# Will this change to a Trainium2 kernel pass its check?

The kernel runs 3 model parts in a row (sdxl, openelm, qwen317) on the 8 cores of one Trainium2 chip. It is written with Tile and Bass and kept as a source tree under src/, which a build step joins into one file. The check builds it, runs it in the instruction-level simulator with the race detector on, and compares the outputs with a reference. The source before the change passes.

## The change

~~~diff
--- a/src/qwen317/ffn.py
+++ b/src/qwen317/ffn.py
@@ -28,7 +28,7 @@
         for i in range(KT):
             pe.wait(*ready[i])
             for ps, w in zip(banks[2 * a:2 * a + 2], ("q_wg", "q_wu")):
-                inst = pe.eng.matmul(ps[:, 0:HALF], t["q_hT"][:, i, :], t[w][:, i, cols], start=i == 0, stop=i == KT - 1)
+                inst = pe.eng.matmul(ps[:, 0:HALF], t["q_hT"][:, i, :], t[f"{w}{i // 8}"][:, i % 8, cols], start=i == 0, stop=i == KT - 1)
         counts.append(pe.did(inst))
     def hidden(a):
         cols = slice(HALF * a, HALF * a + HALF)
@@ -71,9 +71,9 @@
         s.seal(s.act, s.dve)
         warm(s, 5, "q_ffn")
         paced(s, 7, "q_ffn")
-        s.touch(t.bank("q_ffn", "spare"), "q_wg", "q_wu")
+        s.touch(t.bank("q_ffn", "spare"), "q_wg0", "q_wu0", "q_wg1")
         down(s, *up(s, gains(s)))
-        s.finished(s.pe, t["q_hT"], t["q_wg"], t["q_wu"], t["q_hn"], t["q_hid"], t["q_wdn0"], t["q_wdn1"], t["ident"])
+        s.finished(s.pe, t["q_hT"], t["q_wg0"], t["q_wg1"], t["q_wu0"], t["q_wu1"], t["q_hn"], t["q_hid"], t["q_wdn0"], t["q_wdn1"], t["ident"])
         others = k.pair[0], k.pair[2], k.pair[3]
         s.finished(s.act, t["q_hR"], t["q_hT"], t["vecs1"], t["q_sil"], t["epsc"], *others)
         s.finished(s.dve, t["q_hR"], t["q_hT"], t["vecs1"], t["q_sil"], t["q_hn"], t["q_hid"], *others)
--- a/src/qwen317/loads.py
+++ b/src/qwen317/loads.py
@@ -4,8 +4,8 @@
     out = {}
     for i in range(2):
         for n in ("gate", "up"):
-            w, dst = runs(ins["qwen317_w_" + n], 4, 4), t["q_w" + n[0]][:].rearrange("p (g j) n -> p g j n", j=4)
-            for j, load in enumerate(by_row(t["q_w" + n[0]], dst[:, 2 * i:2 * i + 2], w[:, 2 * i:2 * i + 2])):
+            w, dst = runs(ins["qwen317_w_" + n], 4, 4), t[f"q_w{n[0]}{i}"]
+            for j, load in enumerate(by_row(dst, dst[:].rearrange("p (g j) n -> p g j n", j=4), w[:, 2 * i:2 * i + 2])):
                 out[f"q_{n}{4 * i + j}"] = [load]
     w = ins["qwen317_w_down"].rearrange("(a p b) n -> a p b n", a=2, b=3)
     for a in range(2):
--- a/src/qwen317/plan.py
+++ b/src/qwen317/plan.py
@@ -5,8 +5,8 @@
     "q_sum": [("sums", (2, 3), ()), ("spare", (4,), ())],
 }
 REGIONS = [
-    ("q_wg", 0, [128, 16, 768], BF16, "s_rs", "q_ffn"),
-    ("q_wu", 24576, [128, 16, 768], BF16, "e_ag", "q_ffn"),
+    *((f"q_wg{i}", 12288 * i, [128, 8, 768], BF16, "s_rs", "q_ffn") for i in range(2)),
+    *((f"q_wu{i}", 24576 + 12288 * i, [128, 8, 768], BF16, "e_ag", "q_ffn") for i in range(2)),
     *((f"q_wdn{a}", 105472 + 12288 * a, [128, 3, 2048], BF16, "e_ag", "q_ffn") for a in range(2)),
     ("pickQ", 211136, [128, 64], F32, "s_ffn", "q_sum"),
     ("q_hR", 147456, [128, 8, 192], BF16, "q_ag", "q_ffn"),
--- a/src/schedule.py
+++ b/src/schedule.py
@@ -32,14 +32,13 @@
             send_next()
             with section(k, "sums") as s:
                 consts.make_sums(s)
-        stream.go("gate0", sent=["opS0a", "opS0b", "opS0c", "opS1a", "opS1b", "ckvS"])
+        stream.go("gate0", "gate1", sent=["opS0a", "opS0b", "opS0c", "opS1a", "opS1b", "ckvS"])
         cross_kv.halves(k)
         rows.first(k)
         cross.exchange_rows(k)
         cross.run(k)
-        stream.go("gate1", "up0", sent=["h2Sa", "h2Sb"])
+        stream.go("up0", "up1", sent=["h2Sa", "h2Sb"])
         cross.exchange_sums(k)
-        stream.go("up1", sent=["coS0", "coS1"])
         rows.last(k)
         ffn.gather(k)
         setup.burst(k, "small_tables", k.pool, tables.small_loads(k))
~~~

## Review

The change splits the tiles q_wg and q_wu into halves and moves gate1 and up1 to earlier points in src/schedule.py. In what order do the sections and the stream.go calls stand in src/schedule.py before the change?

~~~text
$ cat -n src/schedule.py | sed -n '1,68p'
1	from src.common import consts, setup
2	from src.common.order import section
3	from src.common.stream import Stream
4	from src.openelm import attn as e_attn, ffn as e_ffn, hand_over, loads as e_loads, plan as e_plan, qkv as e_qkv, tables
5	from src.qwen317 import ffn as q_ffn, intake as q_intake, loads as q_loads, plan as q_plan
6	from src.sdxl import attn, cross, cross_kv, ffn, loads as s_loads, plan as s_plan, qkv, rows
7	STEPS = ["setup", "s_self", "s_ckv", "s_mix", "s_oproj", "s_cq", "s_rows", "s_ag", "s_ffn", "s_rs", "e_in", "e_kv", "e_attn", "e_ag", "e_ffn", "e_rs",
8	         "q_in", "q_ag", "q_ffn", "q_rs", "q_sum", "end"]
9	def plan(k):
10	    for table in (consts.REGIONS, s_plan.REGIONS, e_plan.REGIONS, q_plan.REGIONS):
11	        k.t.place_all(table)
12	    for table in (s_plan.BANKS, e_plan.BANKS, q_plan.BANKS):
13	        k.t.plan_banks(table)
14	    return Stream(k, s_loads.loads(k) | e_loads.loads(k) | q_loads.loads(k))
15	def q(what, a, b):
16	    return [f"q_{what}{i}" for i in range(a, b)]
17	def run(k):
18	    stream = plan(k)
19	    with k.tc.manual_schedule():
20	        setup.load_first(k)
21	        stream.go("x", "qkv")
22	        with section(k, "constants") as s:
23	            consts.make(s)
24	        stream.go("ckv", "wo")
25	        setup.load_rows(k)
26	        stream.go("wcq", "wco")
27	        qkv.run(k)
28	        qkv.exchange(k)
29	        with attn.exchange(k) as send_next:
30	            setup.load(k)
31	            attn.run(k)
32	            send_next()
33	            with section(k, "sums") as s:
34	                consts.make_sums(s)
35	        stream.go("gate0", sent=["opS0a", "opS0b", "opS0c", "opS1a", "opS1b", "ckvS"])
36	        cross_kv.halves(k)
37	        rows.first(k)
38	        cross.exchange_rows(k)
39	        cross.run(k)
40	        stream.go("gate1", "up0", sent=["h2Sa", "h2Sb"])
41	        cross.exchange_sums(k)
42	        stream.go("up1", sent=["coS0", "coS1"])
43	        rows.last(k)
44	        ffn.gather(k)
45	        setup.burst(k, "small_tables", k.pool, tables.small_loads(k))
46	        stream.go("down0", "down1", "e_qkv", "e_wo0", "e_wo1", "e_gate", sent=["h3Sab"])
47	        ffn.run(k)
48	        ffn.exchange(k)
49	        hand_over.finish(k)
50	        stream.go("e_wo2", "e_up", *q("gate", 0, 1), sent=["rsS0", "rsS1", "rsS2", "rsS3a", "rsS3b"])
51	        with e_qkv.exchange(k):
52	            hand_over.run(k)
53	        stream.go("e_down", *q("gate", 1, 3), sent=["e_kvS"])
54	        hand_over.own_out(k)
55	        hand_over.store_out(k)
56	        e_attn.run(k)
57	        e_ffn.gather(k)
58	        stream.go(*q("gate", 3, 8), *q("up", 0, 3), sent=["e_hS"])
59	        with e_ffn.exchange(k):
60	            e_ffn.run(k)
61	        stream.go(*q("up", 3, 7), sent=["e_rsS0", "e_rsS1a", "e_rsS1b"])
62	        q_intake.run(k)
63	        q_ffn.gather(k)
64	        stream.go(*q("up", 7, 8), *q("down", 0, 4), sent=["q_hS"])
65	        q_intake.store_out(k)
66	        q_ffn.run(k)
67	        q_ffn.exchange(k)
68	        q_ffn.store_out(k)
~~~

src/schedule.py imports Stream from src/common/stream.py, and the change passes other labels to stream.go. What does stream.go do with its labels and with the sent list, and on which queue?

~~~text
$ cat -n src/common/stream.py | sed -n '1,32p'
1	RING = 6
2	def tiles(w, p=128):
3	    return w.rearrange("(k p) n -> p k n", p=p)
4	def runs(w, groups, tiles):
5	    return w.rearrange("(g p j) n -> p g j n", g=groups, j=tiles)
6	def in_columns(tensor, part, source, n=2):
7	    width = source.shape[-1] // n
8	    return [(tensor, part[..., width * i:width * i + width], source[..., width * i:width * i + width]) for i in range(n)]
9	def by_row(tensor, part, source):
10	    return [(tensor, part[:, :, j], source[:, :, j]) for j in range(source.shape[2])]
11	class Stream:
12	    def __init__(self, k, loads):
13	        self.k, self.loads, self.i = k, loads, 0
14	        self.sems = [k.tc.alloc_semaphore(f"stream{i}") for i in range(RING)]
15	    def issue(self, done, steps):
16	        sp, counts = self.k.sp, [0] * RING
17	        for step in steps:
18	            for tensor, part, source in self.loads[step]:
19	                r = self.i % RING
20	                if counts[r]:
21	                    sp.wait_ge(self.sems[r], counts[r])
22	                sp.dma_start(out=part, in_=source).then_inc(self.sems[r], 16)
23	                counts[r] += 16
24	                done.setdefault((self.sems[r], counts[r]), []).append(tensor[:])
25	                self.i += 1
26	    def go(self, *steps, sent=()):
27	        k, done = self.k, {}
28	        with k.tc.tile_critical(name="stream_" + steps[0], done=done):
29	            for name in sent:
30	                k.sp.clobber_nop([k.sp.lower_ap(k.t[name][:])])
31	            self.issue(done, steps)
32	            next(iter(done.values())).extend(k.t[name][:] for name in sent)
~~~

These lines showed the order of src/schedule.py, and that stream.go issues on k.sp through the RING semaphores after a clobber_nop for each name in sent. Where does src/sdxl/plan.py place the sdxl tiles, and which stages do they span?

~~~text
$ cat -n src/sdxl/plan.py | sed -n '1,77p'
1	from src.common.arena import F32, BF16
2	BANKS = {
3	    "ln1": [("turned", (0, 1, 2), ()), ("vectors", (7,), ()), ("spare", (6,), ())],
4	    "qkv": [("spare", (6,), ()), ("k", (4, 5), ()), ("v", (7, 0), ()), ("q", (1, 2), ()), ("last", (3,), ()), ("mem", (4, 5), ("k",))],
5	    "attn": [("scores", (0, 1), ()), ("turned", (2, 3), ()), ("mixed", (4, 4, 4), ()), ("spare", (7,), ()), ("product", (6,), ()),
6	             ("out0", (5, 7, 6), ("product", "spare")), ("out1", (0, 1, 3, 2), ("scores", "turned")), ("idle", (4,), ("mixed",))],
7	    "rows": [("sums", (0, 1), ()), ("spread", (2, 3, 4, 5), ()), ("small", (2,), ("spread",)),
8	             ("turned", (3, 2), ("spread", "small")), ("keys_turned", (7,), ()), ("next", (4, 5), ("spread",)), ("spare", (6,), ())],
9	    "cross": [("next", (4, 5), ()), ("queries", (6, 7, 6, 7), ()), ("scores", (0, 1, 2, 3), ()), ("spare", (7,), ("queries",)),
10	              ("turned", (0, 1, 2, 3), ("scores",)), ("mixed", (6, 7, 6, 7), ("queries", "spare")), ("theirs", (2, 3), ("turned",))],
11	    "ffn": [("spare", (7,), ()), ("vectors", (6,), ()), ("ring", tuple(range(8)), ("spare", "vectors"))],
12	    "sum": [("sums", (6, 7), ()), ("spare", (4,), ())],
13	}
14	REGIONS = [
15	    ("s_wq", 0, [128, 10, 320], BF16, "setup", "s_self"),
16	    ("s_wk", 6400, [128, 10, 320], BF16, "setup", "s_self"),
17	    ("s_wv", 12800, [128, 10, 320], BF16, "setup", "s_self"),
18	    ("s_wckv", 19200, [128, 2, 16, 160], BF16, "setup", "s_self"),
19	    ("s_wo", 29440, [128, 3, 1280], BF16, "setup", "s_self"),
20	    *((f"opS0{c}", 47360 + 1024 * i, [128, n], BF16, "s_self", "s_mix") for i, (c, n) in enumerate(zip("abc", (512, 512, 256)))),
21	    *((f"opS1{c}", 49920 + 1280 * i, [128, 640], BF16, "s_self", "s_mix") for i, c in enumerate("ab")),
22	    ("s_wcq", 60160, [128, 10, 640], BF16, "setup", "s_rows"),
23	    ("s_wco", 72960, [128, 5, 1280], BF16, "setup", "s_rows"),
24	    ("s_wg", 0, [128, 10, 640], BF16, "s_mix", "s_ffn"),
25	    ("s_wu", 12800, [128, 10, 640], BF16, "s_mix", "s_ffn"),
26	    ("s_wdn", 111360, [128, 5, 1280], BF16, "s_mix", "s_ffn"),
27	    ("stl", 105088, [128, 20], F32, "s_rows", "s_rows"),
28	    ("resid", 133376, [128, 640], F32, "s_oproj", "end"),
29	    ("rows6", 166912, [128, 6, 640], BF16, "setup", "s_rows"),
30	    ("row_down", 135936, [128, 640], BF16, "setup", "e_in"),
31	    ("norm4", 161792, [128, 4, 640], BF16, "s_rows", "s_rows"),
32	    ("xg", 105472, [128, 640], F32, "s_rows", "s_rows"),
33	    *((f"opR{m}", 37120 + 2560 * m, [128, 1280], BF16, "s_self", "s_oproj") for m in range(2)),
34	    ("ckR", 141312, [128, 8, 160], BF16, "s_self", "s_rows"),
35	    ("cvR", 143872, [128, 8, 160], BF16, "s_self", "s_rows"),
36	    ("h3Ra", 146432, [128, 8, 192], BF16, "s_ag", "s_ffn"),
37	    ("h3Rb", 149504, [128, 8, 192], BF16, "s_ag", "s_ffn"),
38	    ("h3Rc", 152576, [128, 8, 256], BF16, "s_ag", "s_ffn"),
39	    ("rsRa", 156672, [128, 3840], BF16, "s_rs", "e_in"),
40	    ("rsRb", 164352, [128, 1280], BF16, "s_rs", "e_in"),
41	    ("y0R", 166912, [128, 8, 640], BF16, "s_ffn", "end"),
42	    *((f"x{j}", 156672 + 2560 * j, [128, 1280], BF16, "setup", "s_self") for j in range(2)),
43	    *((f"xn{j}", 161792 + 2560 * j, [128, 1280], BF16, "s_self", "s_self") for j in range(2)),
44	    ("st1", 132608, [128, 64], F32, "s_self", "s_self"),
45	    ("st2", 132864, [128, 30], F32, "s_self", "s_self"),
46	    ("hT", 177152, [128, 10, 256], BF16, "s_self", "s_self"),
47	    *((name, a, [128, 2, 256], BF16, "s_self", "s_self") for name, a in (("qT", 187392), ("kTo", 188928), ("kTr", 190464))),
48	    *((name, a, [64, 256], BF16, "s_self", "s_self") for name, a in (("qT2", 188416), ("kTo2", 189952), ("kTr2", 191488))),
49	    ("vo", 192000, [128, 2, 320], BF16, "s_self", "s_self"),
50	    ("vr", 193280, [128, 2, 320], BF16, "s_self", "s_self"),
51	    ("P", 194560, [128, 4, 512], BF16, "s_self", "s_self"),
52	    ("PT", 198656, [128, 3, 4, 256], BF16, "s_self", "s_self"),
53	    ("mixS", 52480, [128, 3, 256], BF16, "setup", "s_self"),
54	    ("xr", 204800, [128, 640], BF16, "setup", "s_oproj"),
55	    ("mem", 111360, [128, 2048], BF16, "setup", "s_self"),
56	    ("memT", 115456, [128, 16, 128], BF16, "s_self", "s_self"),
57	    ("ckvS", 146432, [128, 320], BF16, "s_self", "s_mix"),
58	    ("ckT", 92160 + 1280, [128, 5, 128], BF16, "s_rows", "s_rows"),
59	    ("c_xn", 94720, [128, 640], BF16, "s_rows", "s_rows"),
60	    *((f"{n}H", 90880 + 1280 * i, [128, 640], BF16, "s_oproj", "s_rows") for i, n in enumerate(("ck", "cv"))),
61	    *((f"h2{x}a", 85760 + 1280 * i, [128, 2, 3, 64], BF16, "s_rows", "s_rows") for i, x in enumerate("SR")),
62	    *((f"h2{x}b", 86528 + 1280 * i, [128, 2, 2, 64], BF16, "s_rows", "s_rows") for i, x in enumerate("SR")),
63	    *((f"co{x}{b}", 88320 + 640 * (2 * i + b), [128, 320], BF16, "s_rows", "s_rows") for i, x in enumerate("SR") for b in range(2)),
64	    ("cqT", 96000, [128, 10, 64], BF16, "s_rows", "s_rows"),
65	    ("cmT", 97280, [128, 10, 64], BF16, "s_rows", "s_rows"),
66	    ("cP", 98560, [128, 10, 128], BF16, "s_rows", "s_rows"),
67	    ("cPT", 101120, [128, 10, 128], BF16, "s_rows", "s_rows"),
68	    ("stc", 103680, [128, 32], F32, "s_rows", "s_rows"),
69	    ("f_xn", 103808, [128, 640], BF16, "s_rows", "s_rows"),
70	    ("h3Sab", 139776, [128, 2, 3, 64], BF16, "s_rows", "s_ag"),
71	    ("h3Sc", 140544, [128, 2, 2, 64], BF16, "s_rows", "s_ag"),
72	    ("hid", 187392, [128, 5, 512], BF16, "s_ffn", "s_ffn"),
73	    ("gel", 192512, [128, 2, 512], BF16, "s_ffn", "s_ffn"),
74	    *((f"rsS{m}", 194560 + 2560 * m, [128, 1280], BF16, "s_ffn", "s_rs") for m in range(3)),
75	    *((f"rsS3{c}", 202240 + 1280 * i, [128, 640], BF16, "s_ffn", "s_rs") for i, c in enumerate("ab")),
76	    ("y0", 204800, [128, 640], BF16, "e_in", "end"),
77	]
~~~

The stream lines showed that a label indexes a table of loads, given at src/schedule.py line 14. Which tiles do the labels gate0, gate1, up0 and up1 fill in src/sdxl/loads.py?

~~~text
$ cat -n src/sdxl/loads.py | sed -n '1,22p'
1	from src.common.stream import in_columns, runs, tiles
2	from src.sdxl.config import KT_MEM
3	from src.sdxl.cross_kv import RUN
4	def loads(k):
5	    t, ins = k.t, k.ins
6	    out = {"x": [(t[f"x{j}"], t[f"x{j}"][:, :], ins["sdxl_x"][128 * j:128 * j + 128, :]) for j in range(2)]}
7	    out["qkv"] = [(t["s_w" + n], t["s_w" + n][:].rearrange("p (g j) n -> p g j n", j=2), runs(ins["sdxl_w_" + n], 5, 2)) for n in "kvq"]
8	    out["ckv"] = [(t["mem"], t["mem"][:], ins["sdxl_mem"][:, :])]
9	    out["ckv"] += [(t["s_wckv"], t["s_wckv"][:, i].rearrange("p (g j) n -> p g j n", j=RUN), runs(ins[n], KT_MEM // RUN, RUN))
10	                   for i, n in enumerate(("sdxl_w_ck", "sdxl_w_cv"))]
11	    wo, dst = ins["sdxl_w_o"], t["s_wo"]
12	    out["wo"] = [(dst, dst[:, 0:2, :], tiles(wo[0:256, :])), (dst, dst[0:64, 2, :], wo[256:320, :])]
13	    for n, cuts in (("cq", (0, 5, 10)), ("co", (0, 3, 5))):
14	        w, dst = tiles(ins["sdxl_w_" + n]), t["s_w" + n]
15	        out["w" + n] = [(dst, dst[:, a:b, :], w[:, a:b, :]) for a, b in zip(cuts, cuts[1:])]
16	    for n in ("gate", "up"):
17	        dst, w = t["s_w" + n[0]], tiles(ins["sdxl_w_" + n])
18	        for i in range(2):
19	            out[f"{n}{i}"] = [(dst, dst[:, 5 * i:5 * i + 5, :], w[:, 5 * i:5 * i + 5, :])]
20	    for i, load in enumerate(in_columns(t["s_wdn"], t["s_wdn"][:], tiles(ins["sdxl_w_down"]))):
21	        out[f"down{i}"] = [load]
22	    return out
~~~

The sdxl plan showed regions named by stages of STEPS in src/schedule.py. Which openelm regions does src/openelm/plan.py place, and do any lie in bytes 0 to 49152, the range of the new halves?

~~~text
$ cat -n src/openelm/plan.py | sed -n '1,47p'
1	from src.common.arena import F32, BF16
2	BANKS = {
3	    "e_intake": [("picked", (0,), ()), ("small", (1,), ()), ("turned", (2,), ()), ("spare", (7,), ())],
4	    "e_qkv": [("products", (4, 5), ()), ("kv_turned", (3,), ()), ("q_turned", (6,), ())],
5	    "e_attn": [("scores", (0, 1, 2), ()), ("turned", (3, 4, 5), ()), ("values", (6,), ()), ("spare", (7,), ()), ("mixed", (6,), ("values",)),
6	               ("sums", (0,), ("scores",)), ("small", (1,), ("scores",)), ("rows_turned", (2,), ("scores",))],
7	    "e_ffn": [("spare", (7,), ()), ("ring", tuple(range(8)), ("spare",))],
8	    "e_sum": [("sums", (0,), ()), ("spare", (4,), ())],
9	}
10	REGIONS = [
11	    ("e_wq", 25600, [128, 12, 768], BF16, "s_ag", "e_in"),
12	    ("e_wkv", 44032, [128, 2, 12, 192], BF16, "s_ag", "e_in"),
13	    ("e_wo", 53248, [128, 6, 1536], BF16, "s_ag", "e_attn"),
14	    ("e_wg", 71680, [128, 12, 448], BF16, "s_ag", "e_ffn"),
15	    ("e_wu", 82432, [128, 12, 448], BF16, "s_rs", "e_ffn"),
16	    ("e_wdn", 93184, [128, 4, 1536], BF16, "s_ag", "e_ffn"),
17	    ("e_tab", 207360, [96, 4, 5, 32], F32, "s_ffn", "e_in"),
18	    ("e_mask", 209920, [128, 256], BF16, "s_ffn", "e_attn"),
19	    ("e_cs", 210688, [96, 2, 32], BF16, "s_ag", "s_ffn"),
20	    ("e_g", 210816, [96, 2, 64], BF16, "s_ag", "s_ffn"),
21	    ("e_iq", 211072, [128, 1], F32, "s_ag", "s_ffn"),
22	    ("e_ik", 206080, [128, 256], BF16, "s_ffn", "s_ffn"),
23	    ("kvR", 139776, [128, 8, 3, 32], BF16, "e_kv", "e_attn"),
24	    *((f"e_hR{c}", 150528 + 2048 * i, [128, 8, 128], BF16, "e_ag", "e_ffn") for i, c in enumerate("abc")),
25	    ("e_rsRa", 156672, [128, 1536], BF16, "e_rs", "q_in"),
26	    ("e_rsRb", 159744, [128, 1536], BF16, "e_rs", "q_in"),
27	    ("y1R", 61440, [128, 8, 384], BF16, "e_ffn", "end"),
28	    ("ste", 132352, [128, 32], F32, "e_in", "q_in"),
29	    ("e_xn", 177152, [128, 384], BF16, "e_in", "e_attn"),
30	    ("e_hT", 178176, [128, 12, 32], BF16, "e_in", "e_in"),
31	    ("e_q5", 179200, [96, 5, 64], F32, "e_in", "e_in"),
32	    ("e_tmp", 180480, [96, 4, 5, 32], F32, "e_in", "e_in"),
33	    ("e_rot", 183040, [96, 6, 64], BF16, "e_in", "e_in"),
34	    ("e_kvS", 183808, [128, 96], BF16, "e_in", "e_kv"),
35	    ("e_qT", 184064, [64, 3, 128], BF16, "e_in", "e_attn"),
36	    ("e_v", 184832, [128, 3, 2, 64], BF16, "e_attn", "e_attn"),
37	    ("e_P", 185600, [128, 3, 256], BF16, "e_attn", "e_attn"),
38	    ("e_sq", 185600, [96, 5, 64], F32, "e_in", "e_in"),
39	    ("e_PT", 187392, [128, 3, 2, 128], BF16, "e_attn", "e_attn"),
40	    ("e_mT", 188928, [128, 6, 32], BF16, "e_attn", "e_attn"),
41	    ("e_hS", 189440, [128, 12, 32], BF16, "e_attn", "e_ag"),
42	    ("e_hid", 190208, [128, 4, 256], BF16, "e_ffn", "e_ffn"),
43	    ("e_sil", 192512, [128, 2, 256], BF16, "e_ffn", "e_ffn"),
44	    ("e_rsS0", 194560, [128, 1536], BF16, "e_ffn", "e_rs"),
45	    *((f"e_rsS1{c}", 197632 + 1536 * i, [128, 768], BF16, "e_ffn", "e_rs") for i, c in enumerate("ab")),
46	    ("y1", 200704, [128, 384], BF16, "q_in", "end"),
47	]
~~~

The change edits calls of touch and finished, and src/schedule.py line 2 imports section from src/common/order.py. How does src/common/order.py turn the sections into tile dependencies?

~~~text
$ cat -n src/common/order.py | sed -n '1,63p'
1	from contextlib import contextmanager
2	from concourse import mybir
3	class Lane:
4	    def __init__(self, name, eng, sem):
5	        self.name, self.eng, self.sem = name, eng, sem
6	        self.start()
7	    def start(self):
8	        self.n, self.seen = 0, {}
9	    def did(self, inst):
10	        inst.then_inc(self.sem, 1)
11	        self.n += 1
12	        return self.n
13	    def wait(self, lane, n=None):
14	        n = lane.n if n is None else n
15	        if self.seen.get(lane.name, 0) < n:
16	            self.eng.wait_ge(lane.sem, n)
17	            self.seen[lane.name] = n
18	    def copy(self, out, src, scale=None):
19	        if self.name == "act":
20	            return self.did(self.eng.copy(out, src) if scale is None else self.eng.activation(out, src, mybir.ActivationFunctionType.Copy, scale=scale))
21	        if scale is None:
22	            return self.did(self.eng.tensor_copy(out, src))
23	        return self.did(self.eng.tensor_scalar(out=out, in0=src, scalar1=scale, scalar2=None, op0=mybir.AluOpType.mult))
24	    def take(self, pe, n, out, src, scale=None):
25	        self.wait(pe, n)
26	        return self.copy(out, src, scale)
27	class Section:
28	    def __init__(self, k, done):
29	        self.k, self.done, self.last, self.sealed = k, done, [], []
30	        self.pe, self.act, self.dve, self.pool = (k.lanes[n] for n in ("pe", "act", "dve", "pool"))
31	        for lane in k.lanes.values():
32	            lane.start()
33	    def ready(self, lane, n, *tensors):
34	        self.done.setdefault((lane.sem, n), []).extend(t[:] for t in tensors)
35	    def finished(self, lane, *tensors):
36	        self.last.append((lane, [self.k.t[t] if isinstance(t, str) else t for t in tensors]))
37	    def early(self, lane, *parts):
38	        for part in parts:
39	            if lane.name == "act":
40	                lane.did(lane.eng.copy(part, self.k.t["epsc"][0:part.shape[0], 0:1]))
41	            else:
42	                lane.did(lane.eng.memset(part, 0.0))
43	        lane.wait(lane)
44	    def touch(self, bank, *tensors):
45	        for t in tensors:
46	            col = self.k.t[t][:, 0, 0:1]
47	            self.pe.eng.matmul(bank[0:1, 0:1], col, col, start=True, stop=True)
48	    def seal(self, *lanes):
49	        self.sealed += lanes
50	    def close(self):
51	        for lane in self.sealed:
52	            mark = self.k.t["seal_" + lane.name]
53	            lane.did(lane.eng.copy(mark[:], self.k.t["epsc"][0:1, 0:1]) if lane.name == "act" else lane.eng.memset(mark[:], 0.0))
54	            self.finished(lane, mark)
55	        for lane, tensors in self.last:
56	            self.ready(lane, lane.n, *tensors)
57	@contextmanager
58	def section(k, name):
59	    done = {}
60	    with k.tc.tile_critical(name=name, done=done):
61	        s = Section(k, done)
62	        yield s
63	        s.close()
~~~

The order file showed that a section is a tile_critical whose done map names semaphore values per tensor, and that touch is a matmul on column 0 of a tile; q_wu1 alone is left out of the new touch at src/qwen317/ffn.py line 74. The change relies on the meaning of critical sections in Tile. What do the pages under docs say of tile_critical, and on which lines?

~~~text
$ grep -rnE 'tile_critical|clobber_nop|manual_schedule|first use|too many waits|wait slots' docs
(library or docs, not printed)
~~~

The grep in docs pointed to docs/trainium-docs/programming-models/02-tile.md for critical sections. What does the page say on which instruction waits, what done means, and how clobber_nop counts?

~~~text
$ cat -n docs/trainium-docs/programming-models/02-tile.md | sed -n '114,188p'
(library or docs, not printed)
~~~

For sections with done=, the Tile page says that a body instruction waits by itself for earlier work on its tensors. Tensors that alloc_sbuf_tensor_at put on shared bytes under different names count as aliases (self-built SBTensorHandles do not); outside bodies and at their edges, accesses to aliases are ordered whichever bytes they touch. The hazards are q_wu1 without touch, early overwrite of s_wk, s_wv or s_wckv, reuse of coS0 and coS1 bytes, and SP order. The schedule has gate1 and up1 land on the bytes of s_wk and s_wckv, whose stages end in s_self. Which lines of src/sdxl read or finish with s_wq, s_wk, s_wv and s_wckv?

~~~text
$ grep -rnE 's_wckv|s_wv|s_wk|s_wq|"s_w"|s_wo|opR|opS|f"op' src
src/sdxl/cross_kv.py:21:            inst = s.pe.eng.matmul(self.ps.rearrange("p (a n) -> p a n", a=2), t["memT"][:, kk, :], t["s_wckv"][:, :, kk, :], start=kk == 0, stop=kk == KT_MEM - 1)
src/sdxl/attn.py:9:CHUNKS = ((("opS0a", 0, 0, 512), ("opS0b", 0, 512, 512), ("opS0c", 0, 1024, 256)),
src/sdxl/attn.py:10:          (("opS1a", 0, 0, 512), ("opS1a", 512, 512, 128), ("opS1b", 0, 640, 512), ("opS1b", 512, 1152, 128)))
src/sdxl/attn.py:79:                inst = s.pe.eng.matmul(ps[:, 0:width], t["mixS"][:, i, 128 * m:128 * m + 128], t["s_wo"][:, i, a:a + width], start=i == 0, stop=i == 2)
src/sdxl/attn.py:118:        s.finished(s.pe, "qT", "kTo", "kTr", "qT2", "kTo2", "kTr2", "vo", "vr", "P", "PT", "ident", "mixS", "s_wo", "memT", "s_wckv")
src/sdxl/attn.py:124:    return around(k, [cross_kv.sends(k)] + pieces_to_owners([(t["opR0"], [(512 * i, t["opS0" + c]) for i, c in enumerate("abc")]), (t["opR1"], [(0, t["opS1a"]), (640, t["opS1b"])])]))
src/sdxl/rows.py:30:                inst = s.pe.eng.matmul(pair[64 * c:64 * c + 64, b, 0:320], t["sumF"][:, m].rearrange("p h e t -> p (h e t)"), t[f"opR{m}"][:, col:col + 320], start=False, stop=last and m == 1)
src/sdxl/rows.py:45:        s.finished(s.pe, "opR0", "opR1", "sumF", "xr", "turnX", "rows6", "lanes2", "ident", "pair2", "ckH", "c_xn", "stl", *k.pair)
src/sdxl/plan.py:15:    ("s_wq", 0, [128, 10, 320], BF16, "setup", "s_self"),
src/sdxl/plan.py:16:    ("s_wk", 6400, [128, 10, 320], BF16, "setup", "s_self"),
src/sdxl/plan.py:17:    ("s_wv", 12800, [128, 10, 320], BF16, "setup", "s_self"),
src/sdxl/plan.py:18:    ("s_wckv", 19200, [128, 2, 16, 160], BF16, "setup", "s_self"),
src/sdxl/plan.py:19:    ("s_wo", 29440, [128, 3, 1280], BF16, "setup", "s_self"),
src/sdxl/plan.py:20:    *((f"opS0{c}", 47360 + 1024 * i, [128, n], BF16, "s_self", "s_mix") for i, (c, n) in enumerate(zip("abc", (512, 512, 256)))),
src/sdxl/plan.py:21:    *((f"opS1{c}", 49920 + 1280 * i, [128, 640], BF16, "s_self", "s_mix") for i, c in enumerate("ab")),
src/sdxl/plan.py:33:    *((f"opR{m}", 37120 + 2560 * m, [128, 1280], BF16, "s_self", "s_oproj") for m in range(2)),
src/sdxl/loads.py:7:    out["qkv"] = [(t["s_w" + n], t["s_w" + n][:].rearrange("p (g j) n -> p g j n", j=2), runs(ins["sdxl_w_" + n], 5, 2)) for n in "kvq"]
src/sdxl/loads.py:9:    out["ckv"] += [(t["s_wckv"], t["s_wckv"][:, i].rearrange("p (g j) n -> p g j n", j=RUN), runs(ins[n], KT_MEM // RUN, RUN))
src/sdxl/loads.py:11:    wo, dst = ins["sdxl_w_o"], t["s_wo"]
src/sdxl/loads.py:14:        w, dst = tiles(ins["sdxl_w_" + n]), t["s_w" + n]
src/sdxl/loads.py:17:        dst, w = t["s_w" + n[0]], tiles(ins["sdxl_w_" + n])
src/sdxl/qkv.py:19:            project("k", i, 128, HALF, lambda kk: t["s_wk"][:, kk, cols], hT, (act, dve)[i % 2], t["kTo"][:, i, :])
src/sdxl/qkv.py:24:            project("v", j, 128, 64 * HEADS, lambda kk: t["hT"][:, kk, 128 * j:128 * j + 128], lambda kk: t["s_wv"][:, kk, :],
src/sdxl/qkv.py:30:            project("q", i, 128, HALF, lambda kk: t["s_wq"][:, kk, cols], hT, (dve, act)[i % 2], t["qT"][:, i, :], SCALE)
src/sdxl/qkv.py:38:            for a, w in ((0, "s_wk"), (64, "s_wq")):
src/sdxl/qkv.py:48:        s.finished(s.pe, "s_wq", "s_wk", "s_wv", "hT", "xn0", "xn1", "ident", "vstage0", "mem")
src/schedule.py:35:        stream.go("gate0", sent=["opS0a", "opS0b", "opS0c", "opS1a", "opS1b", "ckvS"])
src/common/consts.py:46:    for part in (t["s_wo"][64:128, 2, :], t["mixS"][64:128, 2, :], t["lanes2"][:], t["rows6"][:], t["row_down"][:]):
src/common/consts.py:49:    s.finished(dve, "identf", "ident", "epsc", "s_wo", "mixS", "lanes2", "rows6", "row_down")
~~~

The grep over src showed s_wckv read at src/sdxl/cross_kv.py line 21 and released at src/sdxl/attn.py line 118. Does the section halves in src/sdxl/cross_kv.py read s_wckv again after gate0?

~~~text
$ cat -n src/sdxl/cross_kv.py | sed -n '1,38p'
1	import concourse.bass as bass
2	from src.common.arena import BF16
3	from src.common.order import section
4	from src.sdxl.config import CKV, KT_MEM
5	RUN = 4
6	def turn(s, half):
7	    t, n = s.k.t, KT_MEM // 2
8	    ps = t.bank("qkv", "mem", half).bitcast(BF16).rearrange("p (k n) -> p k n", k=n)
9	    for i in range(n):
10	        g, j = divmod(n * half + i, RUN)
11	        first = 128 * RUN * g + j
12	        inst = s.pe.eng.transpose(ps[:, i, :], t["mem"][:, first:128 * RUN * (g + 1):RUN], t["ident"][:, :])
13	    s.act.take(s.pe, s.pe.did(inst), t["memT"][:, n * half:n * half + n, :], ps)
14	class Products:
15	    def __init__(self, s):
16	        self.s, self.i = s, 0
17	        self.ps = s.k.t.bank("attn", "product")[:, 0:2 * CKV]
18	    def go(self, n):
19	        s, t = self.s, self.s.k.t
20	        for kk in range(self.i, min(self.i + n, KT_MEM)):
21	            inst = s.pe.eng.matmul(self.ps.rearrange("p (a n) -> p a n", a=2), t["memT"][:, kk, :], t["s_wckv"][:, :, kk, :], start=kk == 0, stop=kk == KT_MEM - 1)
22	            if kk == KT_MEM - 1:
23	                self.made = s.pe.did(inst)
24	        self.i += n
25	    def take(self):
26	        n = self.s.act.take(self.s.pe, self.made, self.s.k.t["ckvS"][:, :], self.ps)
27	        self.s.ready(self.s.act, n, self.s.k.t["ckvS"])
28	        return n
29	def sends(k):
30	    t = k.t
31	    return [(t[dst][:], t["ckvS"][:, CKV * i:CKV * i + CKV], "repeat", "R p f -> S p R f", {}) for i, dst in enumerate(("ckR", "cvR"))], [t["ckR"][:], t["cvR"][:]]
32	def halves(k):
33	    t = k.t
34	    with section(k, "halves") as s:
35	        for n in ("ck", "cv"):
36	            src = t[n + "R"][:].rearrange("p (h r) f -> p h (r f)", h=2)[:, bass.ds(k.pool_pid() % 2, 1)].squeeze(1)
37	            s.ready(s.pool, s.pool.did(s.pool.eng.tensor_copy(t[n + "H"][:], src)), t[n + "H"])
38	        s.finished(s.pool, "ckR", "cvR")
~~~

The grep over src showed s_wckv in the finished list at src/sdxl/attn.py line 118. On which engine count is it released, and does the cross_kv work stand before that count in the section?

~~~text
$ cat -n src/sdxl/attn.py | sed -n '84,124p'
84	    t = k.t
85	    with section(k, "attn") as s:
86	        s.early(s.act, t["st2"][:, 1:2], t["P"][:, 0, 0:1])
87	        s.early(s.dve, t["st2"][:, 0:1])
88	        make_pairs(s)
89	        heads, source = Heads(s), cross_kv.Products(s)
90	        heads.scores(0)
91	        heads.scores(1)
92	        warm(s, 8, "attn", cut=4)
93	        heads.normalize(0)
94	        for u in range(2, 10):
95	            heads.scores(u)
96	            if u < 4:
97	                warm(s, 1 + u % 2, "attn")
98	            source.go((0, 0, 0, 3, 3, 3, 2, 3, 2, 0)[u])
99	            if u > 7:
100	                heads.project(0, (0,), (u - 8,))
101	            heads.normalize(u - 1)
102	            heads.turn(u - 2)
103	            if u == 6:
104	                heads.mix(0)
105	        heads.normalize(9)
106	        put = source.take()
107	        warm(s, 3, "attn", "idle", cut=2)
108	        heads.turn(8)
109	        heads.mix(1)
110	        heads.turn(9)
111	        s.pe.wait(s.act, max(put, heads.exp[9]))
112	        heads.project(0, (0,), (2,))
113	        heads.mix(2)
114	        heads.project(0, (1,))
115	        heads.project(0, (2,))
116	        heads.project(1, (0, 1, 2))
117	        warm(s, 2, "attn", "idle", cut=2)
118	        s.finished(s.pe, "qT", "kTo", "kTr", "qT2", "kTo2", "kTr2", "vo", "vr", "P", "PT", "ident", "mixS", "s_wo", "memT", "s_wckv")
119	        s.seal(s.act, s.dve)
120	        s.finished(s.act, "P", "PT", "mixS", "st2", "epsc", *k.pair)
121	        s.finished(s.dve, "P", "PT", "st2", *k.pair)
122	def exchange(k):
123	    t = k.t
124	    return around(k, [cross_kv.sends(k)] + pieces_to_owners([(t["opR0"], [(512 * i, t["opS0" + c]) for i, c in enumerate("abc")]), (t["opR1"], [(0, t["opS1a"]), (640, t["opS1b"])])]))
~~~

The grep over src showed s_wq, s_wk and s_wv at src/sdxl/qkv.py lines 19 to 38 and released at line 48. Does the PE count at line 48 stand after all reads of these tiles?

~~~text
$ cat -n src/sdxl/qkv.py | sed -n '8,56p'
8	    t = k.t
9	    with section(k, "qkv") as s:
10	        act, dve = s.act, s.dve
11	        ready = ln1.run(s)
12	        warm(s, 2, "qkv")
13	        hT = lambda kk: t["hT"][:, kk, :]
14	        def project(what, i, m, n, lhs, rhs, lane, out, scale=None):
15	            ps = t.bank("qkv", what, i)[0:m, 0:n]
16	            lane.take(s.pe, accumulate(s, ps, lhs, rhs, ready, ready=ready), out, ps, scale)
17	        for i in range(2):
18	            cols = slice(128 * i, 128 * i + 128)
19	            project("k", i, 128, HALF, lambda kk: t["s_wk"][:, kk, cols], hT, (act, dve)[i % 2], t["kTo"][:, i, :])
20	        s.ready(act, act.n, t["kTo"])
21	        s.ready(dve, dve.n, t["kTo"])
22	        keys = act.n, dve.n
23	        for j in range(2):
24	            project("v", j, 128, 64 * HEADS, lambda kk: t["hT"][:, kk, 128 * j:128 * j + 128], lambda kk: t["s_wv"][:, kk, :],
25	                    (dve, act)[j], t["vo"][:, j, :])
26	        s.ready(act, act.n, t["vo"])
27	        s.ready(dve, dve.n, t["vo"])
28	        for i in range(2):
29	            cols = slice(128 * i, 128 * i + 128)
30	            project("q", i, 128, HALF, lambda kk: t["s_wq"][:, kk, cols], hT, (dve, act)[i % 2], t["qT"][:, i, :], SCALE)
31	        s.ready(act, act.n, t["qT"])
32	        s.ready(dve, dve.n, t["qT"])
33	        s.pe.wait(act, keys[0])
34	        s.pe.wait(dve, keys[1])
35	        cross_kv.turn(s, 0)
36	        ps = t.bank("qkv", "last")[:, 0:HALF]
37	        for kk in ready:
38	            for a, w in ((0, "s_wk"), (64, "s_wq")):
39	                inst = s.pe.eng.matmul(ps[a:a + 64, :], t[w][:, kk, 256:320], hT(kk), start=kk == list(ready)[0], stop=kk == list(ready)[-1])
40	        n = s.pe.did(inst)
41	        s.ready(dve, dve.take(s.pe, n, t["kTo2"][:], ps[0:64, :]), t["kTo2"])
42	        s.ready(act, act.take(s.pe, n, t["qT2"][:], ps[64:128, :], SCALE), t["qT2"])
43	        for lane in (act, dve):
44	            s.ready(lane, lane.n, k.pair[0], k.pair[1], k.pair[3])
45	        cross_kv.turn(s, 1)
46	        s.ready(act, act.n, k.pair[2])
47	        s.seal(act, dve)
48	        s.finished(s.pe, "s_wq", "s_wk", "s_wv", "hT", "xn0", "xn1", "ident", "vstage0", "mem")
49	        s.finished(act, "hT", "st1", "vecs0", "epsc", "memT")
50	        s.finished(dve, "hT", "st1", "vecs0", "x0", "x1", "xn0", "xn1")
51	def exchange(k):
52	    t = k.t
53	    def rows(to):
54	        src = t[f"x{to // 4}"][32 * (to % 4):32 * (to % 4) + 32, :]
55	        return [(t["xr"][64 * c + 32:64 * c + 64, :], src[:, 640 * c:640 * c + 640]) for c in range(2)]
56	    to_sibling(k, [(t["kTr"], t["kTo"]), (t["vr"], t["vo"]), (t["kTr2"], t["kTo2"])], own=(t["xr"], rows))
~~~

s_wckv, s_wk, s_wq and s_wv are released at PE counts that stand after their reads.

## Verdict

1. The change splits q_wg and q_wu into halves, issues gate1 and up1 earlier, drops the clobber_nop on coS0 and coS1, and leaves q_wu1 without a touch.
2. Placement: the halves cover 0 to 49152 with the old stages. s_wg, s_wu, e_wq and e_wkv end in s_ffn or e_in, before the overlapping halves begin. K-tile 8i+4g+j is stored and read at half i, index 4g+j, so the values agree.
3. Early overwrite: gate1 covers s_wk, and up1 covers part of s_wckv. Tile orders these aliases at the edges of the sections. PE releases s_wk at src/sdxl/qkv.py line 48 and s_wckv at src/sdxl/attn.py line 118, after their reads; halves reads neither.
4. Counts: the load order is unchanged, so each load keeps its ring semaphore. Neither new section repeats one of the six, and each DMA is listed for its tile.
5. SP order: up1 moves ahead of the sums exchange. Its waits concern earlier PE work and the h2S sends, so no cycle appears.
6. coS0 and coS1: e_wu reuses their bytes, and the alias rule makes e_up wait.
7. The heaviest risk is q_wu1: its first read is the product of step 8. With done=, Tile adds waits to body instructions for earlier work on their tensors, so the touch is likely a matter of time. q_wu1 is in the finished list. The way Tile lowers that wait was not read in code; this small doubt stays open.

Forecast: passes.

## The check

~~~text
tile_stack_sdxl_openelm_qwen317.py: 41 modules, 1868 lines
Relative error of output 0 in the simulator: 4.930e-03
Relative error of output 1 in the simulator: 6.267e-03
Relative error of output 2 in the simulator: 7.393e-03
1 passed
~~~

## What the pass rests on

The check passed, so the missing touch on q_wu1 did no harm and its loads were ordered before the PE products by the values that src/common/stream.py line 24 lists. Which lines of lib/concourse name the race detector or RaceCondition?

~~~text
$ grep -rnE 'RaceCondition|vector.?clock|happens.before|race.?detector' lib/concourse
(library or docs, not printed)
~~~

Which lines of docs describe the race detector?

~~~text
$ grep -rnE 'RaceCondition|vector clock|happens.before|[Rr]ace detect' docs
(library or docs, not printed)
~~~

The grep over lib/concourse pointed to lib/concourse/race_detector.pyi, whose lines 41 to 54 name the exceptions and whose line 141 names RaceCondition again. Do lines 56 to 135 of that file say when a DMA write counts as ordered before a later access on another engine?

~~~text
$ cat -n lib/concourse/race_detector.pyi | sed -n '56,135p'
(library or docs, not printed)
~~~

Does the same file state, from its line 136 on, whether a DMA that nothing waits for raises RaceCondition at a later read?

~~~text
$ cat -n lib/concourse/race_detector.pyi | sed -n '136,200p'
(library or docs, not printed)
~~~

Those lines state no RaceCondition rule for an unwaited read. A load with no later awaited load on its ring, before the products, is likely the exposed one. Does listing q_wu1 for q_up7 at the value of q_up3 make the first PE read of it race?

The untouched q_wu1 rests on the values listed at src/common/stream.py line 24: Tile makes the products of src/qwen317/ffn.py wait until each listed load has arrived. The patch moves q_up7 to the end of the stream of q_up3 to q_up6, and lists q_wu1 for it at the value of q_up3, while its own value lists no tile. PE then waits for q_up3 to q_up6 and for no value of q_up7. The DMA write of q_up7 and the matmul of step 11 should be unordered, which the race detector should report.

~~~diff
--- a/src/common/stream.py
+++ b/src/common/stream.py
@@ -21,7 +21,8 @@
                     sp.wait_ge(self.sems[r], counts[r])
                 sp.dma_start(out=part, in_=source).then_inc(self.sems[r], 16)
                 counts[r] += 16
-                done.setdefault((self.sems[r], counts[r]), []).append(tensor[:])
+                listed = done.setdefault((self.sems[r], counts[r]), [])
+                (next(iter(done.values())) if step == "q_up7" else listed).append(tensor[:])
                 self.i += 1
     def go(self, *steps, sent=()):
         k, done = self.k, {}
--- a/src/schedule.py
+++ b/src/schedule.py
@@ -57,10 +57,10 @@
         stream.go(*q("gate", 3, 8), *q("up", 0, 3), sent=["e_hS"])
         with e_ffn.exchange(k):
             e_ffn.run(k)
-        stream.go(*q("up", 3, 7), sent=["e_rsS0", "e_rsS1a", "e_rsS1b"])
+        stream.go(*q("up", 3, 8), sent=["e_rsS0", "e_rsS1a", "e_rsS1b"])
         q_intake.run(k)
         q_ffn.gather(k)
-        stream.go(*q("up", 7, 8), *q("down", 0, 4), sent=["q_hS"])
+        stream.go(*q("down", 0, 4), sent=["q_hS"])
         q_intake.store_out(k)
         q_ffn.run(k)
         q_ffn.exchange(k)
~~~

A data race is likely: the build should succeed, and the race detector should raise RaceCondition between the SP DMA write of q_up7 into q_wu1 and the PE matmul of step 11 that reads it.

~~~text
tile_stack_sdxl_openelm_qwen317.py: 41 modules, 1869 lines
E   concourse.bass_interp.WorkerRaceCondition: Worker process crashed during simulation: 1 (exit code 1), 2 (exit code 1), 3 (exit code 1), 5 (exit code 1), 6 (exit code 1), 7 (exit code 1), 8 (exit code 1)
E   Worker 1 raised bass_rust.RaceCondition: Single-core race (core 0)
E   READ(timed_kernel/q_wu1_236) without proper synchronization with prior op WRITE(timed_kernel/q_wu1_236) that updates stream3 to 128, but this READ only waited on stream3 >= 112. The prior op is SDMA packets on HWDGE queue of SP (qSPDynamicHW) engines 0,1,2,3,4,5,6,7,8,9,10,11,12,13,14,15 (#64 on engine 0).
E   Prior Instruction I-7293 :  SP DMACopy out=[dt.bfloat16@timed_kernel/q_wu1_236_set+2304:[[6144, 128], [3072, 2], [1, 768]]] in=[dt.bfloat16@qwen317_w_up_set+788736:[[3072, 128], [393216, 2], [1, 768]]] queue=qSPDynamicHW mode=Copy oob_is_err=True cce_op=AluOpType.bypass single_packet=False ant_dge_precooked=True  update:S[stream3]+=16 layer=timed_kernel
E   Current Instruction I-8042 :  PE Matmult out=[dt.float32@pair0_set+512:[[1024, 128], [1, 384]]] in=[dt.bfloat16@timed_kernel/q_wu1_236_set+2304:[[6144, 128], [1, 384]], dt.bfloat16@timed_kernel/q_hT_245_set+1408:[[2048, 128], [1, 128]]] start_tensor_calc=False stop_tensor_calc=False tile_size=(128, 128) tile_position=(0, 0)  layer=timed_kernel
E   Prior WRITE AP: PhysicalAccessPattern(ap=[[6144, 128], [3072, 2], [1, 768]], offset=2304, dtype=dt.bfloat16, dynamic_ap_info=None, memref='timed_kernel/q_wu1_236', memsetref='timed_kernel/q_wu1_236_set', shape_register=None, bass_ap=None)
E   Current READ AP: PhysicalAccessPattern(ap=[[6144, 128], [1, 384]], offset=2304, dtype=dt.bfloat16, dynamic_ap_info=None, memref='timed_kernel/q_wu1_236', memsetref='timed_kernel/q_wu1_236_set', shape_register=None, bass_ap=None)
E   Shadow view of prior WRITE:1956
E   Shadow view of current READ:2088
E   Prior Instruction Traceback:
E     File "test_sim_stack_sdxl_openelm_qwen317.py", line 1161, in test_tile_stack_sdxl_openelm_qwen317
E       _rtest()
E     File "test_sim_stack_sdxl_openelm_qwen317.py", line 867, in test_tile_stack_sdxl_openelm_qwen317
E       _ret = tile_stack_sdxl_openelm_qwen317_kernel(tc, ins, outs)
E     File "src/main.py:14, in tile_stack_sdxl_openelm_qwen317_kernel
E       schedule__run(common_kernel__Kernel(tc, ins, outs, schedule__STEPS))
E     File "src/schedule.py:60, in schedule__run
E       stream.go(*schedule__q("up", 3, 8), sent=["e_rsS0", "e_rsS1a", "e_rsS1b"])
E     File "src/common/stream.py:32, in go
E       self.issue(done, steps)
E     File "src/common/stream.py:22, in issue
E       sp.dma_start(out=part, in_=source).then_inc(self.sems[r], 16)
E   Current Instruction Traceback:
E     File "test_sim_stack_sdxl_openelm_qwen317.py", line 1161, in test_tile_stack_sdxl_openelm_qwen317
E       _rtest()
E     File "test_sim_stack_sdxl_openelm_qwen317.py", line 867, in test_tile_stack_sdxl_openelm_qwen317
E       _ret = tile_stack_sdxl_openelm_qwen317_kernel(tc, ins, outs)
E     File "src/main.py:14, in tile_stack_sdxl_openelm_qwen317_kernel
E       schedule__run(common_kernel__Kernel(tc, ins, outs, schedule__STEPS))
E     File "src/schedule.py:65, in schedule__run
E       qwen317_ffn__run(k)
E     File "src/qwen317/ffn.py:75, in qwen317_ffn__run
E       qwen317_ffn__down(s, *qwen317_ffn__up(s, qwen317_ffn__gains(s)))
E     File "src/qwen317/ffn.py:45, in qwen317_ffn__up
E       products(0)
E     File "src/qwen317/ffn.py:31, in products
E       inst = pe.eng.matmul(ps[:, 0:qwen317_config__HALF], t["q_hT"][:, i, :], t[f"{w}{i // 8}"][:, i % 8, cols], start=i == 0, stop=i == qwen317_config__KT - 1)
E   caused by RuntimeError: in instruction I-8042: OpDebugInfo(OpDebugInfoData { op_name: None, tensorizer_id: None, filename: Some("tile_stack_sdxl_openelm_qwen317.py"), lineno: Some(1067), bass_funcname: Some("qwen317_ffn__up.<locals>.products"), kernel_name: Some("test_tile_stack_sdxl_openelm_qwen317:timed_kernel"), 
E   (The other workers' errors are in this exception's `raised`, and on stderr.)
1 failed
~~~

## Why

In the changed kernel, src/common/stream.py line 24 lists each half of q_wg and q_wu under the stream semaphore value of every load that fills it, and the check passed although q_wu1 has no touch. The try moved q_up7 into the preceding stream section and listed q_wu1 for it at the value of q_up3. The detector then raised RaceCondition: the PE matmul read q_wu1 having waited only for stream3 >= 112, while the SP write of q_up7 raises stream3 to 128. The runs do not isolate the earlier gate1 and up1, the dropped coS0 and coS1, or the move of q_up7 from its new listing. In these runs, the kernel passed where each weight load's tile was listed at that load's own value, and raced where q_up7's tile was listed for it at q_up3's value.

Read before the verdict: src/schedule.py:1-68, src/common/stream.py:1-32, src/sdxl/plan.py:1-77, src/sdxl/loads.py:1-22, src/openelm/plan.py:1-47, src/common/order.py:1-63, docs/trainium-docs/programming-models/02-tile.md:114-188, src/sdxl/cross_kv.py:1-38, src/sdxl/attn.py:84-124, src/sdxl/qkv.py:8-56.
